# Will this change to a Trainium2 kernel pass its check?

The kernel runs 3 model parts in a row (ditl, santa, persimmon) on the 8 cores of one Trainium2 chip. It is written with Tile and Bass and kept as a source tree under src/, which a build step joins into one file. The check builds it, runs it in the instruction-level simulator with the race detector on, and compares the outputs with a reference. The source before the change passes.

## The change

~~~diff
--- a/src/common/env.py
+++ b/src/common/env.py
@@ -5,6 +5,7 @@
         self.tc, self.nc, self.ins, self.outs, self.arena = tc, tc.nc, ins, outs, arena
         self.sems = [[tc.alloc_semaphore(f"{e}{i}") for e in ENGINES] for i in range(2)]
         self.stream = self.consts = self.pid = None
+        self.later = []
         self.y0_all = self.nc.dram_tensor("y0_all", [8, 128, 1024], BF16)
         self.y1 = [self.nc.dram_tensor(f"y1_{g}", [4, 8, 48, 512], BF16) for g in range(2)]
 
--- a/src/common/exchange.py
+++ b/src/common/exchange.py
@@ -22,7 +22,7 @@
         to = peers[rank]
         cc.remote_dma(dst[rank], src, remote_sem=cc.sems[slot], pid=to.peer_pid, routing_id=to.peer_routing_id, dma_engine_mask=to.peer_dma_mask)
         if rank == 0 and sends:
-            cc.wait_inc(cc.sems[slot], sends * sum(p.peer_dma_mask.bit_count() for p in peers), acquire=[whole])
+            cc.wait_inc(cc.sems[slot], sends * sum(p.peer_dma_mask.bit_count() for p in peers), acquire=whole if isinstance(whole, list) else [whole])
 def from_core_7(env, cc, slot, dst, src):
     for arm in env.tc.SwitchCoreId([mybir.EngineType.Pool], n=128):
         rank = arm.logical % CORES
--- a/src/santa/ffn.py
+++ b/src/santa/ffn.py
@@ -24,12 +24,12 @@
         env.stream.go(nc.tensor)
         s.free(s.pe, h2s, *ws)
         s.free(s.act, getattr(m, f"hid{g}{part}"), m.cols)
-def down(env, m, g, nb, between=None):
+def down(env, m, g, nb, i, between=None):
     nc, a, hids = env.nc, env.arena, [getattr(m, f"hid{g}{i}") for i in range(4)]
     part = getattr(m, f"part{g}{nb % (4, 3)[g]}")
     ws = [env.stream.get(f"b_down{j}") for j in range(4)]
-    with section(env, f"b_down{g}{nb}", nb % 2) as s:
-        groups = Groups(env, s, (6, 7) if nb % 2 == 0 else (7, 6))
+    with section(env, f"b_down{g}{nb}", i % 2) as s:
+        groups = Groups(env, s, (6, 7) if i % 2 == 0 else (7, 6))
         for t in range(3):
             def matmuls(bank):
                 for k in range(cfg.HID):
@@ -43,23 +43,29 @@
         s.free(s.pe, *hids, *ws)
         s.free(s.act, part)
     return part
-def add_up(env, m, g, nb, which, b, stats=None):
-    nc, a, fold, rows = env.nc, env.arena, env.consts.fold, slice(64 * (nb // 2), 64 * (nb // 2) + 48)
-    z, ps, cols = getattr(m, f"z{nb}"), env.arena.bank(b), slice(nb % 2 * 512, nb % 2 * 512 + 512)
-    y, x1 = (m.ya, m.yb)[nb % 2], (m.x10, m.x11)[g]
-    with section(env, f"b_sum{g}{nb}", which) as s:
+def add_up(env, m, g, nbs, which, b, stats=None, go=False):
+    nc, a, pair = env.nc, env.arena, nbs[0] % 2
+    fold, ps, cols = env.consts.fold[:].rearrange("p t f -> p (t f)"), a.bank(b), slice(512 * pair, 512 * pair + 512)
+    zs, y, x1 = [getattr(m, f"z{nb}") for nb in nbs], (m.ya, m.yb)[pair], (m.x10, m.x11)[g]
+    rows = slice(0, 128) if len(nbs) == 2 else slice(64 * (nbs[0] // 2), 64 * (nbs[0] // 2) + 64)
+    with section(env, f"b_sum{g}{nbs[0]}", which) as s:
+        if len(nbs) == 2:
+            nc.tensor.matmul(ps, m.zeros[:], env.consts.blocks[0:1].rearrange("p b f -> p (b f)"), start=True, stop=False, skip_group_check=True)
         for t in range(3):
-            last = nc.tensor.matmul(ps[rows], fold[:, t, :], z[:, t, :], start=t == 0, stop=t == 2)
-        if g == 0 and nb == 3:
+            f = fold[:, 48 * t : min(48 * t + 64, 144)]
+            for nb, z in zip(nbs, zs):
+                at = 64 * (nb // 2)
+                last = nc.tensor.matmul(ps[at : at + f.shape[1]], f, z[:, t, :], start=t == 0 and len(nbs) == 1, stop=t == 2, skip_group_check=True)
+        if go:
             env.stream.go(nc.tensor)
         nc.vector.wait_ge(s.pe.sem, s.pe.up(last))
         n = s.dve.up(nc.vector.tensor_tensor(out=y[rows], in0=ps[rows], in1=x1[rows, cols], op=ADD))
         s.free(s.dve, *a.banks(b))
         if stats is not None:
             nc.vector.wait_ge(s.dve.sem, n)
-            s.dve.up(nc.vector.bn_stats(out=stats[rows, 6 * (nb % 2) : 6 * (nb % 2) + 6], in_=y[rows]))
+            s.dve.up(nc.vector.bn_stats(out=stats[rows, 6 * pair : 6 * pair + 6], in_=y[rows]))
             s.free(s.dve, stats)
-        s.free(s.pe, z, fold)
+        s.free(s.pe, *zs, env.consts.fold, *((m.zeros, env.consts.blocks) if len(nbs) == 2 else ()))
         s.free(s.dve, y, x1)
-    return y[rows]
+    return [y[64 * (nb // 2) : 64 * (nb // 2) + 48] for nb in nbs]
 
--- a/src/santa/layer.py
+++ b/src/santa/layer.py
@@ -83,78 +83,76 @@
         ffn.up(env, m, 1, 3, env.b_up)
         env.stream.pause()
         out.add_bias(env, m, 0, 4)
-def down(env, cc, slot, g, nb, between=None, then=None):
+def down(env, cc, slot, g, nb, i, between=None, then=None):
     m = env.santa
-    part = ffn.down(env, m, g, nb, between)
+    part = ffn.down(env, m, g, nb, i, between)
     if then:
         then(env)
     exchange.scatter(cc, slot, getattr(m, f"z{nb}")[:], part[:], "R (S i) t f -> S (R i) t f", i=16)
     env.stream.sent(part)
-def add_up(env, cc, slot, g, nb, which, b=None, later=None, sends=1):
-    m, dst, whole = env.santa, env.y1[g][nb], env.y1[g][nb - sends + 1 : nb + 1] if sends > 1 else env.y1[g][nb]
-    y = ffn.add_up(env, m, g, nb, which, 4 + nb % 2 if b is None else b, env.persimmon.work if g else None)
-    send = lambda: exchange.to_core_0(env, cc, slot, [dst[r] for r in range(8)], y, whole, sends)
-    send() if later is None else later.append(send)
+def add_up(env, cc, slot, g, nbs, which, b, later=None, go=False, wait=True, before=()):
+    waits = [*before, *nbs]
+    for i, (nb, y) in enumerate(zip(nbs, ffn.add_up(env, env.santa, g, nbs, which, b, env.persimmon.work if g else None, go))):
+        n = len(waits) if wait and i == len(nbs) - 1 else 0
+        send = lambda cc, nb=nb, y=y, n=n: exchange.to_core_0(env, cc, slot, [env.y1[g][nb][r] for r in range(8)], y, [env.y1[g][k] for k in waits], n)
+        send(cc) if later is None else later.append(send)
 def store(env, g, nb):
     cols = slice(nb * 512, (nb + 1) * 512)
     with exchange.on_core_0(env):
         env.nc.sync.dma_start(out=env.outs[1][384 * g : 384 * g + 384, cols].rearrange("(r i) f -> r i f", i=48), in_=env.y1[g][nb])
 def block_1(env):
     tc, m, stream = env.tc, env.santa, env.stream
-    landing = [m.z0[:], m.z1[:], m.z2[:], m.z3[:], env.y1[1][0:2]]
-    with tc.collective(replica_groups=ALL, shared_outs=landing, sems=6) as cc:
-        for nb in range(4):
-            down(env, cc, nb, 1, nb)
-            ditl.store(env, nb)
-            if nb:
-                persimmon.load_projection(env, nb - 1)
-            if nb > 1:
-                add_up(env, cc, 2 + nb, 1, nb - 2, nb % 2)
-def block_0(env):
-    tc, m, c, stream, later = env.tc, env.santa, env.persimmon, env.stream, []
-    with tc.collective(replica_groups=ALL, shared_outs=[c.hs[:], c.xr[:], env.y1[1][2:4], m.z0[:]], sems=5) as cc:
+    with tc.collective(replica_groups=ALL, shared_outs=[m.z0[:], m.z1[:], m.z2[:], m.z3[:]], sems=4) as cc:
+        for i, nb in enumerate(out.ORDER):
+            down(env, cc, i, 1, nb, i)
+            ditl.store(env, i)
+            if i:
+                persimmon.load_projection(env, i - 1)
         ffn.up(env, m, 0, 0, env.b_up)
         stream.pause()
         ditl.store(env, 4)
+        add_up(env, None, 1, 1, (0, 2), 1, 6, env.later)
+        add_up(env, None, 2, 1, (1, 3), 0, 7, env.later)
+def block_0(env):
+    tc, m, c, stream = env.tc, env.santa, env.persimmon, env.stream
+    with tc.collective(replica_groups=ALL, shared_outs=[c.hs[:], c.xr[:], env.y1[1][:, :, :, :], m.z0[:]], sems=5) as cc:
+        ffn.up(env, m, 0, 1, env.b_up, persimmon.level(env))
+        for send in env.later:
+            send(cc)
+        stream.pause()
         ditl.store(env, 5)
-        add_up(env, cc, 1, 1, 2, 1, 6, later)
-        ffn.up(env, m, 0, 1, env.b_up)
+        persimmon.load_values(env, (0,))
+        persimmon.norm(env)
+        persimmon.share(env, cc, 0, 4)
+        ffn.up(env, m, 0, 2, env.b_up)
         stream.pause()
-        persimmon.load_values(env, (0,))
         store(env, 1, 0)
-        add_up(env, cc, 2, 1, 3, 0, 7, later)
-        ffn.up(env, m, 0, 2, env.b_up, persimmon.level(env))
-        for send in later:
-            send()
+        store(env, 1, 2)
+        ffn.up(env, m, 0, 3, env.b_up)
         stream.pause()
         store(env, 1, 1)
-        persimmon.norm(env)
-        persimmon.share(env, cc, 0, 4)
-        ffn.up(env, m, 0, 3, env.b_up)
-        stream.pause()
-        store(env, 1, 2)
-        down(env, cc, 3, 0, 0, persimmon.project(env), persimmon.rotate)
+        down(env, cc, 3, 0, 0, 0, persimmon.project(env), persimmon.rotate)
         store(env, 1, 3)
         persimmon.load_values(env, (1, 2))
     landing = [m.z1[:], m.z2[:], m.z3[:], c.mixes[:], c.ys[:], env.y1[0][:, :, :, :]]
     with tc.collective(replica_groups=ALL, shared_outs=landing, sems=8) as cc:
-        down(env, cc, 0, 0, 1, persimmon.score(env))
+        down(env, cc, 0, 0, 2, 1, persimmon.score(env))
         persimmon.load_output(env)
         persimmon.maxima(env)
-        down(env, cc, 1, 0, 2, persimmon.exponents(env))
-        add_up(env, cc, 4, 0, 0, 1, sends=0)
-        down(env, cc, 2, 0, 3, persimmon.weigh(env))
+        down(env, cc, 1, 0, 1, 2, persimmon.exponents(env))
+        down(env, cc, 2, 0, 3, 3, persimmon.weigh(env))
         persimmon.weigh_rest(env)
         persimmon.mix(env, cc, 3)
-        add_up(env, cc, 4, 0, 1, 0, sends=2)
-        add_up(env, cc, 5, 0, 2, 1)
-        add_up(env, cc, 6, 0, 3, 0)
-        warm.up(env, 5, 3, 1)
+        add_up(env, cc, 4, 0, (0,), 0, 4, wait=False)
+        add_up(env, cc, 4, 0, (2,), 1, 5, before=(0,))
+        add_up(env, cc, 5, 0, (1,), 0, 4)
+        add_up(env, cc, 6, 0, (3,), 1, 5, go=True)
+        warm.up(env, 5, 3, 0)
         persimmon.output(env, cc, 7)
         store(env, 0, 0)
+        store(env, 0, 2)
         stream.pause()
         store(env, 0, 1)
-        store(env, 0, 2)
         store(env, 0, 3)
         stream.close()
         persimmon.finish(env)
--- a/src/santa/out.py
+++ b/src/santa/out.py
@@ -7,6 +7,7 @@
     bias.load(env.nc.sync, m.brow, halves)
 def build(env, m):
     nc, c = env.nc, env.consts
+    nc.vector.memset(m.zeros[:], 0.0)
     for lo in (0, 64):
         rows = slice(lo, lo + 64)
         wide = lambda t: t[rows, rows].unsqueeze(1).broadcast_to([64, 2, 64])
--- a/src/santa/plan.py
+++ b/src/santa/plan.py
@@ -32,6 +32,7 @@
     "mix1": ([128, 2, 384], BF16, A + 2 * KB),
     "pairs32": ([128, 128], F32, A + 27 * KB),
     "pairs16": ([128, 128], BF16, A + 27 * KB + 512),
+    "zeros": ([1, 128], BF16, A + 27 * KB + 768),
     **{f"po1{i}": ([128, 3, 512], BF16, SLOTS[5 + i // 2] + i % 2 * 3 * KB) for i in range(4)},
     **{f"po0{i}": ([128, 3, 512], BF16, A + (18, 21, 28, 31)[i] * KB) for i in range(4)},
     **{f"zo{g}{i}": ([128, 3, 512], BF16, SLOTS[8 + 2 * g + i // 2] + i % 2 * 3 * KB) for g in range(2) for i in range(4)},
~~~

## Review

The diff changes the wait in exchange.to_core_0 so that its argument whole can be a list of y1 parts, and moves sends between collectives. This look at src/common/exchange.py, from the second hunk, asks how the sends, semaphores and waits of to_core_0 and scatter are set.

~~~text
$ cat -n src/common/exchange.py | sed -n '1,60p'
1	from contextlib import contextmanager
2	from concourse import mybir
3	from concourse.replica_groups import get_cc_xor_peer_info
4	from src.common.types import CORES
5	class Due:
6	    total = {}
7	def _land(cc, slot, inc, wait, acquire, sources=()):
8	    key = (id(cc), slot)
9	    Due.total[key] = Due.total.get(key, 0) + inc
10	    if wait:
11	        cc.wait_inc(cc.sems[slot], Due.total.pop(key), acquire=acquire if isinstance(acquire, list) else [acquire], acquire_for_writing=list(sources))
12	def gather(cc, slot, dst, src, pattern, wait=True, acquire=None):
13	    inc = cc.remote_dma_broadcast_einops(dst, src, remote_sem=cc.sems[slot], repeat=pattern)
14	    _land(cc, slot, inc, wait, dst if acquire is None else acquire)
15	def scatter(cc, slot, dst, src, pattern, wait=True, acquire=None, **sizes):
16	    inc = cc.remote_dma_broadcast_einops(dst, src, remote_sem=cc.sems[slot], rearrange=pattern, sizes=sizes or None)
17	    _land(cc, slot, inc, wait, dst if acquire is None else acquire)
18	def to_core_0(env, cc, slot, dst, src, whole, sends=1):
19	    for arm in env.tc.SwitchCoreId([mybir.EngineType.Pool], n=128):
20	        rank = arm.logical % CORES
21	        peers = [get_cc_xor_peer_info(arm.logical - rank + r, r, node_id_4=arm.node_id_4) for r in range(CORES)]
22	        to = peers[rank]
23	        cc.remote_dma(dst[rank], src, remote_sem=cc.sems[slot], pid=to.peer_pid, routing_id=to.peer_routing_id, dma_engine_mask=to.peer_dma_mask)
24	        if rank == 0 and sends:
25	            cc.wait_inc(cc.sems[slot], sends * sum(p.peer_dma_mask.bit_count() for p in peers), acquire=[whole])
26	def from_core_7(env, cc, slot, dst, src):
27	    for arm in env.tc.SwitchCoreId([mybir.EngineType.Pool], n=128):
28	        rank = arm.logical % CORES
29	        peers = [get_cc_xor_peer_info(arm.logical - rank + 7, 7 ^ r, node_id_4=arm.node_id_4) for r in range(CORES)]
30	        for r, to in enumerate(peers if rank == 7 else ()):
31	            cc.remote_dma(dst, src(r), remote_sem=cc.sems[slot], pid=to.peer_pid, routing_id=to.peer_routing_id, dma_engine_mask=to.peer_dma_mask)
32	        cc.wait_inc(cc.sems[slot], peers[rank].peer_dma_mask.bit_count(), acquire=[dst])
33	@contextmanager
34	def on_core_0(env):
35	    with env.tc.If(env.pid == 0):
36	        yield
~~~

In to_core_0, rank 0 alone waits, for sends times the summed bit counts of the peers' DMA masks, and the sender's source is not acquired there. From the diff's second ffn.py hunk, this look asks which PSUM bank groups and semaphore sections down and add_up use.

~~~text
$ cat -n src/santa/ffn.py | sed -n '1,70p'
1	from src.common.groups import Groups
2	from src.common.section import section
3	from src.common.types import ACT, ADD
4	from src.santa import config as cfg
5	def gelu(env, m, s, g, n, bank, bias):
6	    out = getattr(m, f"hid{g}{n // 2}")[:, n % 2, :].rearrange("p (t s i) -> p s t i", t=3, s=8)
7	    return env.nc.scalar.activation(out, bank[:, 0:384].rearrange("p (s t i) -> p s t i", s=8, t=3), ACT.Gelu_apprx_tanh, bias=m.cols[:, bias + n : bias + n + 1])
8	def up(env, m, g, part, bias, between=None):
9	    nc, a, h2s = env.nc, env.arena, (m.h2s0, m.h2s1)[g]
10	    ws = [env.stream.get(f"b_up{j}") for j in range(4)]
11	    with section(env, f"b_up{g}{part}", part % 2) as s:
12	        groups = Groups(env, s, (4, 5))
13	        for n in (2 * part, 2 * part + 1):
14	            def matmuls(bank):
15	                for k in range(cfg.KT):
16	                    last = nc.tensor.matmul(bank[:, 0:384], ws[k // 4][:, k % 4, n * 128 : (n + 1) * 128], h2s[:, :, k, :], start=k == 0, stop=k == cfg.KT - 1)
17	                return last
18	            groups.run(matmuls, (nc.scalar, s.act, lambda bank: [gelu(env, m, s, g, n, bank, bias)]))
19	            s.free(s.act, a.psum[4 + n % 2])
20	            if between and n % 2 == 0:
21	                between(s)
22	        if g == 0 and part == 3:
23	            nc.scalar.preload_act_table(ACT.Exp)
24	        env.stream.go(nc.tensor)
25	        s.free(s.pe, h2s, *ws)
26	        s.free(s.act, getattr(m, f"hid{g}{part}"), m.cols)
27	def down(env, m, g, nb, between=None):
28	    nc, a, hids = env.nc, env.arena, [getattr(m, f"hid{g}{i}") for i in range(4)]
29	    part = getattr(m, f"part{g}{nb % (4, 3)[g]}")
30	    ws = [env.stream.get(f"b_down{j}") for j in range(4)]
31	    with section(env, f"b_down{g}{nb}", nb % 2) as s:
32	        groups = Groups(env, s, (6, 7) if nb % 2 == 0 else (7, 6))
33	        for t in range(3):
34	            def matmuls(bank):
35	                for k in range(cfg.HID):
36	                    last = nc.tensor.matmul(bank, hids[k // 2][:, k % 2, t * 128 : (t + 1) * 128], ws[k // 2][:, k % 2, nb * 512 : (nb + 1) * 512], start=k == 0, stop=k == cfg.HID - 1)
37	                return last
38	            groups.run(matmuls, (nc.scalar, s.act, lambda bank: [nc.scalar.copy(part[:, t, :], bank)]))
39	            if between:
40	                between(s, t)
41	            s.free(s.act, a.psum[groups.banks[t % 2]])
42	        env.stream.go(nc.tensor)
43	        s.free(s.pe, *hids, *ws)
44	        s.free(s.act, part)
45	    return part
46	def add_up(env, m, g, nb, which, b, stats=None):
47	    nc, a, fold, rows = env.nc, env.arena, env.consts.fold, slice(64 * (nb // 2), 64 * (nb // 2) + 48)
48	    z, ps, cols = getattr(m, f"z{nb}"), env.arena.bank(b), slice(nb % 2 * 512, nb % 2 * 512 + 512)
49	    y, x1 = (m.ya, m.yb)[nb % 2], (m.x10, m.x11)[g]
50	    with section(env, f"b_sum{g}{nb}", which) as s:
51	        for t in range(3):
52	            last = nc.tensor.matmul(ps[rows], fold[:, t, :], z[:, t, :], start=t == 0, stop=t == 2)
53	        if g == 0 and nb == 3:
54	            env.stream.go(nc.tensor)
55	        nc.vector.wait_ge(s.pe.sem, s.pe.up(last))
56	        n = s.dve.up(nc.vector.tensor_tensor(out=y[rows], in0=ps[rows], in1=x1[rows, cols], op=ADD))
57	        s.free(s.dve, *a.banks(b))
58	        if stats is not None:
59	            nc.vector.wait_ge(s.dve.sem, n)
60	            s.dve.up(nc.vector.bn_stats(out=stats[rows, 6 * (nb % 2) : 6 * (nb % 2) + 6], in_=y[rows]))
61	            s.free(s.dve, stats)
62	        s.free(s.pe, z, fold)
63	        s.free(s.dve, y, x1)
64	    return y[rows]
~~~

Beside ffn.py, the layer.py hunk of the diff reorders block_1 and block_0. This look asks what order of sections, banks, sends and stream pauses stands above the changed functions.

~~~text
$ cat -n src/santa/layer.py | sed -n '1,80p'
1	from src.common import exchange, warm
2	from src.common.section import section
3	from src.common.types import ALL
4	from src.ditl import layer as ditl
5	from src.persimmon import layer as persimmon
6	from src.persimmon import weights as persimmon_weights
7	from src.santa import attention, ffn, fold, ln, out, plan, qkv, weights
8	def load(env):
9	    env.santa = env.arena.table("b", plan.TABLE)
10	    env.pack_b = fold.load(env, env.santa)
11	    out.build(env, env.santa)
12	def early(env):
13	    nc, m = env.nc, env.santa
14	    env.pack_b.turn(nc, env.arena.bank(3), env.consts.ident)
15	    fold.bias(env, m)
16	    weights.out(env)
17	    persimmon_weights.keys(env, (1, 2))
18	def give(cc, slot, m, g, i):
19	    nb = out.ORDER[i]
20	    zs = [getattr(m, f"zo{g}{n}")[:] for n in out.ORDER[i - 1 : i + 1]] if i % 2 else None
21	    exchange.scatter(cc, slot + i // 2, getattr(m, f"zo{g}{nb}")[:], getattr(m, f"po{g}{nb}")[:], "R (S i) t f -> S (R i) t f", i=16, wait=i % 2 == 1, acquire=zs)
22	def attention_half(env):
23	    tc, m, x, c = env.tc, env.santa, env.ditl.y, env.consts
24	    landing = [m.xs0[:], m.xs1[:], m.kvs[:]] + [getattr(m, f"zo1{n}")[:] for n in range(4)]
25	    with tc.collective(replica_groups=ALL, shared_outs=landing, sems=5) as cc:
26	        warm.up(env, 2, 7)
27	        ln.first(env, m, x)
28	        exchange.gather(cc, 0, m.xs1[:], m.xt[:, 1], "R p k i -> S p R k i")
29	        env.pack_b.out(env.nc, m.cols[:], "b_q", "b_m")
30	        fold.bias_out(env, m)
31	        qkv.keys_values(env, m)
32	        exchange.gather(cc, 1, m.kvs[:], m.kv[:], "R p k t -> S p R k t")
33	        exchange.gather(cc, 2, m.xs0[:], m.xt[:, 0], "R p k i -> S p R k i")
34	        out.load(env, m)
35	        persimmon.load(env)
36	        env.stream.behind(m.xt, m.kv)
37	        weights.up(env, range(4))
38	        persimmon_weights.keys(env, (0,))
39	        warm.up(env, 24, 3)
40	        qkv.later(env, m)
41	        attention.run(env, m, out.Products(env, m, 1, (1, 3)))
42	        for i in range(4):
43	            give(cc, 3, m, 1, i)
44	    at = {name: env.pack_b.at[name][0] for name in env.pack_b.at}
45	    env.b_up, gains = at["b_up"], (at["g_m"], at["b_m"])
46	    landing = [getattr(m, f"zo0{n}")[:] for n in range(4)] + [m.h2s1[:], m.h2s0[:], env.y0_all[:, :, :]]
47	    with tc.collective(replica_groups=ALL, shared_outs=landing, sems=5) as cc:
48	        rest, one, two = out.Products(env, m, 0, (1, 3, 6, 7)), ln.Second(env, m, 1, c.power3), ln.Second(env, m, 0, c.power4)
49	        out.products(env, rest, 3, 1)
50	        out.sums(env, m, 1, 0, x, 0)
51	        out.products(env, rest, 3, 1)
52	        with section(env, "b_ln2", 0) as s:
53	            out.add(env, m, s, 1, 1, x)
54	            one.spread(s)
55	            turns = iter((2, 2, 2, 0))
56	            one.level(s, lambda: rest.run(s, next(turns), dve=False))
57	            env.nc.tensor.wait_ge(s.dve.sem, s.dve.n)
58	            one.turn(s, gains)
59	        exchange.gather(cc, 2, m.h2s1[:], m.h21[:], "R p k i -> S p R k i")
60	        env.stream.behind(m.h21)
61	        weights.down(env, (0, 1))
62	        persimmon.coefficients(env)
63	        persimmon.turn_keys(env, range(12), 0)
64	        out.add_bias(env, m, 1, 6, hold_pool=True)
65	        for i in range(4):
66	            give(cc, 0, m, 0, i)
67	        env.stream.behind(*(getattr(m, f"po0{n}") for n in range(4)))
68	        weights.down(env, (2, 3))
69	        ffn.up(env, m, 1, 0, env.b_up)
70	        env.stream.pause()
71	        ffn.up(env, m, 1, 1, env.b_up)
72	        env.stream.pause()
73	        out.sums(env, m, 0, 0, x, 0)
74	        ditl.finish(env, cc, 4)
75	        with section(env, "b_ln2b", 1) as s:
76	            out.add(env, m, s, 0, 1, x)
77	            two.spread(s)
78	        ffn.up(env, m, 1, 2, env.b_up, two.level)
79	        env.stream.pause()
80	        with section(env, "b_ln2c", 1) as s:
~~~

The plan.py hunk places zeros at A plus 27 KB plus 768 bytes, beside pairs16. This look asks who else lies there, and where z0 to z3, ya, yb, x10 and x11 lie.

~~~text
$ cat -n src/santa/plan.py | sed -n '1,75p'
1	from src.common.types import BF16, F32, KB
2	A = 4 * KB
3	T = A + 196 * KB
4	SLOTS = [A + (100 + 8 * i) * KB for i in range(12)]
5	TABLE = {
6	    "wf": ([128, 8, 512], BF16, A + 44 * KB),
7	    "ga": ([128, 2, 2, 8], BF16, A + 58 * KB + 512),
8	    "ga32": ([128, 2, 2, 8], F32, A + 58 * KB + 576),
9	    "fold": ([128, 2, 256], F32, A + 59 * KB),
10	    "rows": ([44, 128], BF16, A + 43 * KB),
11	    "cols": ([128, 44], F32, T + 6688),
12	    "bias": ([128, 4], F32, T + 6880),
13	    "work": ([128, 64], F32, A + 8 * KB),
14	    "brow": ([128, 1024], BF16, A),
15	    "xn": ([128, 1024], BF16, A + 6 * KB),
16	    "xt": ([128, 2, 8, 48], BF16, A + 40 * KB),
17	    "xs0": ([128, 8, 8, 48], BF16, A + 12 * KB),
18	    "xs1": ([128, 8, 8, 48], BF16, A + 18 * KB),
19	    "kv": ([128, 2, 96], BF16, A + 42 * KB),
20	    "kvs": ([128, 8, 2, 96], BF16, A + 64 * KB),
21	    "q": ([128, 2, 768], BF16, A + 28 * KB),
22	    "kt": ([128, 768], BF16, A + 31 * KB),
23	    "vt": ([128, 768], BF16, A + 32 * KB + 512),
24	    "v": ([128, 6, 128], BF16, A + 34 * KB),
25	    "p": ([128, 3, 768], BF16, A + 18 * KB),
26	    "pt": ([128, 2, 768], BF16, A + 24 * KB),
27	    "mixq": ([128, 2, 128], BF16, A + 52 * KB),
28	    "nm": ([128, 12], F32, A + 52 * KB + 512),
29	    "sums": ([128, 12], F32, A + 52 * KB + 576),
30	    "rec": ([128, 12], F32, A + 52 * KB + 640),
31	    "mix0": ([128, 2, 384], BF16, A + 3 * KB + 512),
32	    "mix1": ([128, 2, 384], BF16, A + 2 * KB),
33	    "pairs32": ([128, 128], F32, A + 27 * KB),
34	    "pairs16": ([128, 128], BF16, A + 27 * KB + 512),
35	    **{f"po1{i}": ([128, 3, 512], BF16, SLOTS[5 + i // 2] + i % 2 * 3 * KB) for i in range(4)},
36	    **{f"po0{i}": ([128, 3, 512], BF16, A + (18, 21, 28, 31)[i] * KB) for i in range(4)},
37	    **{f"zo{g}{i}": ([128, 3, 512], BF16, SLOTS[8 + 2 * g + i // 2] + i % 2 * 3 * KB) for g in range(2) for i in range(4)},
38	    "x11": ([128, 1024], F32, A + 12 * KB),
39	    "x10": ([128, 1024], F32, A + 16 * KB),
40	    "xn21": ([128, 1024], BF16, A + 36 * KB),
41	    "xn20": ([128, 1024], BF16, A + 2 * KB),
42	    "h21": ([128, 16, 48], BF16, A + 24 * KB),
43	    "h20": ([128, 16, 48], BF16, A + 25 * KB + 512),
44	    "h2s1": ([128, 8, 16, 48], BF16, A + 40 * KB),
45	    "h2s0": ([128, 8, 16, 48], BF16, A + 52 * KB),
46	    **{f"hid{g}{i}": ([128, 2, 384], BF16, A + (28 + 6 * g) * KB + 1536 * i) for g in range(2) for i in range(4)},
47	    **{f"part1{i}": ([128, 3, 512], BF16, (A + 20 * KB, SLOTS[11], SLOTS[11] + 3 * KB)[i]) for i in range(3)},
48	    **{f"part0{i}": ([128, 3, 512], BF16, A + (52 + 3 * i) * KB) for i in range(4)},
49	    **{f"z{i}": ([128, 3, 512], BF16, A + (64 + 3 * i) * KB) for i in range(4)},
50	    "ya": ([128, 512], BF16, A + 5 * KB),
51	    "yb": ([128, 512], BF16, A + 6 * KB),
52	}
~~~

In plan.py zeros fills A plus 27 KB plus 768 to A plus 28 KB, after pairs16; z0 to z3 lie from A plus 64 KB, ya at A plus 5 KB. This look asks which tiles of the persimmon plan lie on those bytes.

~~~text
$ grep -rnE 'KB\b|\bA = |\bT = ' src/persimmon
src/persimmon/plan.py:1:from src.common.types import BF16, F32, KB
src/persimmon/plan.py:2:A = 4 * KB
src/persimmon/plan.py:3:T = A + 196 * KB
src/persimmon/plan.py:5:    "xn": ([128, 1024], BF16, A + 34 * KB),
src/persimmon/plan.py:6:    "h": ([128, 16, 48], BF16, A + 38 * KB),
src/persimmon/plan.py:7:    "hs": ([128, 16, 48], BF16, A + 40 * KB),
src/persimmon/plan.py:10:    "qd": ([48, 4, 2, 64], BF16, A + 3 * KB),
src/persimmon/plan.py:11:    "v": ([48, 4, 64], BF16, A + 39 * KB + 512),
src/persimmon/plan.py:12:    "rot": ([48, 2, 4, 64], F32, A + 26 * KB),
src/persimmon/plan.py:13:    "t2": ([48, 2, 4, 64], F32, A + 10 * KB),
src/persimmon/plan.py:14:    "sel": ([128, 192, 8], F32, A + 40 * KB),
src/persimmon/plan.py:15:    "px": ([128, 24, 9, 8], BF16, A + 46 * KB),
src/persimmon/plan.py:16:    "rec": ([128, 192], F32, A + 50 * KB),
src/persimmon/plan.py:17:    "u": ([128, 192], BF16, A + 51 * KB),
src/persimmon/plan.py:18:    "vp": ([64, 192], F32, A + 34 * KB),
src/persimmon/plan.py:19:    "mixes": ([128, 8, 2, 48], BF16, A + 36 * KB + 512),
src/persimmon/plan.py:20:    "ys": ([48, 8, 256], BF16, A + 20 * KB),
src/persimmon/plan.py:29:    "e9": ([128, 24, 9], F32, A + 34 * KB + 768),
src/persimmon/plan.py:30:    "small": ([128, 4, 32], F32, A + 35 * KB + 608),
src/persimmon/plan.py:31:    "mix": ([128, 2, 48], BF16, A + 9 * KB + 256),
src/persimmon/plan.py:32:    "gb": ([128, 2, 16], BF16, A + 9 * KB + 448),
src/persimmon/plan.py:33:    "gains": ([48, 2, 64], BF16, A + 9 * KB + 512),
src/persimmon/plan.py:34:    "angle": ([48, 2, 16], BF16, A + 9 * KB + 768),
src/persimmon/plan.py:36:    "sf": ([48, 2, 32], F32, A + 8 * KB + 512),
src/persimmon/plan.py:37:    "work": ([128, 32], F32, A + 8 * KB + 768),
src/persimmon/plan.py:39:    "ss": ([48, 24], F32, A + 9 * KB),
~~~

ffn.py reads consts.fold as flat columns and the diff feeds consts.blocks to the zero matmul. This look asks how fold, blocks, the arena's banks and table, and the sections' free and semaphores are set in src/common.

~~~text
$ grep -rnE 'fold|blocks|def |\.sems|KB\b|memset' src/common
src/common/tokens.py:3:def own_rows(x, pid):
src/common/tokens.py:5:def all_rows(out):
src/common/norm.py:2:def stats(nc, s, x, work, i):
src/common/norm.py:4:def normalise(nc, s, out, x, work, groups, eps, minus_half, power, rows=slice(0, 128), idle=lambda count, n: None):
src/common/norm.py:18:def square(nc, s, w, groups):
src/common/norm.py:25:def level(nc, s, out, x, w, groups, eps, minus_half, power, pairs, bank, idle=lambda: None):
src/common/norm.py:45:def chunks(x):
src/common/norm.py:47:def places(env, first, n):
src/common/norm.py:49:def turn(nc, s, banks, cols, ident, ready):
src/common/warm.py:2:def one(env, bank):
src/common/warm.py:4:    return env.nc.tensor.matmul(env.arena.bank(bank), c.ones[:], c.blocks[:].rearrange("p b f -> p (b f)"), start=True, stop=True)
src/common/warm.py:5:def pace(env, bank):
src/common/warm.py:6:    def f(count, n):
src/common/warm.py:11:def up(env, n, bank, which=0):
src/common/warm.py:17:        s.free(s.pe, c.ones, c.blocks, *env.arena.banks(bank))
src/common/bias.py:1:def load(eng, rows, vectors):
src/common/bias.py:4:def start(nc, bank, ones, rows, i, cols, stop=False):
src/common/section.py:4:    def __init__(self, sem):
src/common/section.py:6:    def up(self, inst, by=1):
src/common/section.py:11:    def __init__(self, sems, done):
src/common/section.py:15:    def free(self, count, *tensors, at=None):
src/common/section.py:18:def section(env, name, which=0):
src/common/section.py:20:    s = Section(env.sems[which], done)
src/common/arena.py:1:from src.common.types import F32, KB, P
src/common/arena.py:2:SLAB = 207 * KB
src/common/arena.py:5:    def __init__(self, nc, stack):
src/common/arena.py:12:    def place(self, name, shape, dtype, at):
src/common/arena.py:18:    def table(self, layer, rows):
src/common/arena.py:23:    def bank(self, i, n=1):
src/common/arena.py:25:    def banks(self, *which):
src/common/groups.py:2:    def __init__(self, env, s, banks):
src/common/groups.py:5:    def run(self, matmuls, *outs):
src/common/stream.py:1:from src.common.types import BF16, KB
src/common/stream.py:2:SLOT = 8 * KB
src/common/stream.py:4:RING = 104 * KB
src/common/stream.py:5:CACHE = 80 * KB
src/common/stream.py:7:    def __init__(self, env):
src/common/stream.py:9:        self.sems = [env.tc.alloc_semaphore(f"slot{i}") for i in range(SLOTS + 3)]
src/common/stream.py:12:    def behind(self, *sources):
src/common/stream.py:17:    def sent(self, source):
(83 lines in all)
~~~

The persimmon grep shows rot at A plus 26 KB, which reaches zeros in time of rotate; the printed lines of the common grep gave no definition of blocks or fold. From the out.py hunk, this look asks what ORDER is, and whether rows 48 to 63 and 112 to 127 of x11 are written.

~~~text
$ cat -n src/santa/out.py | sed -n '1,80p'
1	from src.common import bias
2	from src.common.section import section
3	from src.common.types import ADD
4	ORDER = (0, 2, 1, 3)
5	def load(env, m):
6	    halves = [env.ins[name][h : h + 1024] for name in ("santa_b_o", "santa_b_down") for h in (0, 1024)]
7	    bias.load(env.nc.sync, m.brow, halves)
8	def build(env, m):
9	    nc, c = env.nc, env.consts
10	    for lo in (0, 64):
11	        rows = slice(lo, lo + 64)
12	        wide = lambda t: t[rows, rows].unsqueeze(1).broadcast_to([64, 2, 64])
13	        nc.vector.tensor_scalar_mul(m.pairs32[rows].rearrange("p (b f) -> p b f", b=2), wide(c.ident32), 0.5)
14	        nc.vector.tensor_copy(m.pairs16[rows].rearrange("p (b f) -> p b f", b=2), wide(c.ident))
15	class Products:
16	    def __init__(self, env, m, g, banks):
17	        self.env, self.m, self.g, self.banks, self.at, self.busy = env, m, g, banks, 0, {}
18	    def run(self, s, n, dve=True):
19	        nc, m, g, w, mix = self.env.nc, self.m, self.g, self.env.stream.get("b_o"), (self.m.mix0, self.m.mix1)[self.g]
20	        for _ in range(n):
21	            nb, j, b = ORDER[self.at // 3], self.at % 3, self.banks[self.at % len(self.banks)]
22	            count, value, before = self.busy.get(b, (None, 0, None))
23	            if before is s:
24	                nc.tensor.wait_ge(count.sem, value)
25	            bank, part = self.env.arena.bank(b), getattr(m, f"po{g}{nb}")
26	            for h in range(2):
27	                last = nc.tensor.matmul(bank, mix[:, h, 128 * j : 128 * j + 128], w[:, h, 512 * nb : 512 * nb + 512], start=h == 0, stop=h == 1)
28	            eng, count, copy = ((nc.scalar, s.act, nc.scalar.copy), (nc.vector, s.dve, nc.vector.tensor_copy))[self.at % 2 and dve]
29	            eng.wait_ge(s.pe.sem, s.pe.up(last))
30	            self.busy[b] = (count, count.up(copy(part[:, j, :], bank)), s)
31	            s.free(count, part, self.env.arena.psum[b])
32	            self.at += 1
33	        s.free(s.pe, mix, w)
34	def products(env, p, n, which):
35	    with section(env, "b_out", which) as s:
36	        p.run(s, n)
37	def add(env, m, s, g, pair, x):
38	    nc, c, b = env.nc, env.consts, 4 + 2 * (1 - g) + pair
39	    ps, own, cols = env.arena.bank(b), slice(64 * g, 64 * g + 64), slice(512 * pair, 512 * pair + 512)
40	    nc.tensor.matmul(ps, m.pairs16[own], x[own, cols], start=True, stop=False, skip_group_check=True)
41	    halves = [(h, slice(64 * h, 64 * h + 48)) for h in range(2)]
42	    for h, rows in halves:
43	        nc.tensor.matmul(ps[rows], c.ones[32 * h : 32 * h + 1, 0:48], m.brow[32 * h : 32 * h + 1, cols], start=False, stop=False, skip_group_check=True)
44	    zs = [getattr(m, f"zo{g}{pair + 2 * h}") for h in range(2)]
45	    for t in range(3):
46	        for h, rows in halves:
47	            last = nc.tensor.matmul(ps[rows], c.fold[:, t, :], zs[h][:, t, :], start=False, stop=t == 2, skip_group_check=True)
48	    nc.vector.wait_ge(s.pe.sem, s.pe.up(last))
49	    n = s.dve.up(nc.vector.bn_stats(out=work(m, g)[:, 6 * pair : 6 * pair + 6], in_=ps))
50	    nc.scalar.wait_ge(s.dve.sem, n)
51	    x1 = (m.x10, m.x11)[g]
52	    s.act.up(nc.scalar.copy(x1[:, cols], ps))
53	    s.free(s.pe, m.pairs16, x, m.brow, c.ones, c.fold, *zs)
54	    s.free(s.dve, m.work)
55	    s.free(s.act, x1, *env.arena.banks(b))
56	def work(m, g):
57	    return m.work[:, 32 * g : 32 * g + 32]
58	def sums(env, m, g, pair, x, which):
59	    with section(env, "b_x1", which) as s:
60	        add(env, m, s, g, pair, x)
61	def add_bias(env, m, g, first, hold_pool=False):
62	    nc, a, c, x1 = env.nc, env.arena, env.consts, (m.x10, m.x11)[g]
63	    with section(env, "b_bd", 0) as s:
64	        for pair in range(2):
65	            b, cols = first + pair, slice(512 * pair, 512 * pair + 512)
66	            for h in range(2):
67	                p = slice(64 + 32 * h, 65 + 32 * h)
68	                last = nc.tensor.matmul(a.bank(b)[64 * h : 64 * h + 64], c.ones[p, 0:64], m.brow[p, cols], start=True, stop=True)
69	            nc.vector.wait_ge(s.pe.sem, s.pe.up(last))
70	            s.dve.up(nc.vector.tensor_tensor(out=x1[:, cols], in0=a.bank(b), in1=x1[:, cols], op=ADD))
71	            s.free(s.dve, *a.banks(b))
72	        if hold_pool:
73	            nc.gpsimd.wait_ge(s.pe.sem, s.pe.n)
74	        s.free(s.pe, m.brow, c.ones)
75	        s.free(s.dve, x1)
~~~

The layer.py hunk moves persimmon.level, norm, load_values and share. This look at the persimmon layer asks which slots those calls use, and what reads ya and yb.

~~~text
$ cat -n src/persimmon/layer.py | sed -n '1,80p'
1	from src.common import consts, exchange
2	from src.persimmon import keys, ln, out, plan, prepare, proj, scores, softmax, values, weights
3	from src.persimmon import rotate as turns
4	def load(env):
5	    m = env.persimmon = env.arena.table("c", plan.TABLE)
6	    prepare.load(env, m)
7	def coefficients(env):
8	    for t in (env.santa.ya, env.santa.yb, env.persimmon.work):
9	        env.nc.gpsimd.memset(t[:], 1.0)
10	    prepare.coefficients(env, env.persimmon)
11	    consts.ready_pool(env)
12	def turn_keys(env, ns, which):
13	    keys.turn(env, env.persimmon, ns, which)
14	def load_projection(env, i):
15	    weights.projection(env, i)
16	def load_values(env, js):
17	    weights.values(env, js)
18	def load_output(env):
19	    weights.out(env)
20	def level(env):
21	    m = env.santa
22	    return lambda s: ln.level(env, env.persimmon, s, (m.ya, m.yb), m.pairs32)
23	def norm(env):
24	    ln.run(env, env.persimmon)
25	def share(env, cc, slot, slot2):
26	    m, ys = env.persimmon, (env.santa.ya, env.santa.yb)
27	    exchange.from_core_7(env, cc, slot, m.hs[:], lambda r: m.h[:])
28	    exchange.from_core_7(env, cc, slot2, m.xr[:], lambda r: ys[r // 2 % 2][64 * (r // 4) : 64 * (r // 4) + 48, (r % 2) * 256 : (r % 2 + 1) * 256])
29	def project(env):
30	    return lambda s, t: proj.run(env, env.persimmon, s) if t == 0 else None
31	def rotate(env):
32	    turns.run(env, env.persimmon)
33	    out.base(env, env.persimmon)
34	def score(env):
35	    def step(s, t):
36	        if t == 1:
37	            turns.place(env, env.persimmon, s)
38	        for j in ((), (0,), (1, 2))[t]:
39	            scores.part(env, env.persimmon, s, j)
40	    return step
41	def maxima(env):
42	    softmax.maxima(env, env.persimmon)
43	def exponents(env):
44	    return lambda s, t: softmax.exponents(env, env.persimmon, s) if t == 0 else None
45	def weigh(env):
46	    softmax.spread(env, env.persimmon)
47	    def step(s, t):
48	        m = env.persimmon
49	        values.sums(env, m, s) if t == 0 else values.part(env, m, s, t - 1)
50	    return step
51	def weigh_rest(env):
52	    values.finish(env, env.persimmon)
53	def mix(env, cc, slot):
54	    exchange.gather(cc, slot, env.persimmon.mixes[:], env.persimmon.mix[:], "R p k t -> S p R k t")
55	def output(env, cc, slot):
56	    m = env.persimmon
57	    out.run(env, m)
58	    exchange.to_core_0(env, cc, slot, [m.ys[:, r, :] for r in range(8)], m.y[:], m.ys[:])
59	def finish(env):
60	    with exchange.on_core_0(env):
61	        env.nc.sync.dma_start(out=env.outs[2][:, :], in_=env.persimmon.ys[:].rearrange("p r f -> p (r f)"))
~~~

The diff passes blocks, fold and later through env and changes the section numbers. This look asks where blocks, fold, ones and pairs are defined and used, and which tiles are placed from A plus 24 KB to A plus 27 KB.

~~~text
$ grep -rnE 'blocks|fold\b|\.fold|"ones|"pairs|A \+ 27|A \+ 2[4-7] \* KB|\(2[4-7], ' src
src/ditl/layer.py:39:        qkv.fold(env, m, 1)
src/ditl/attention.py:29:        return nc.vector.tensor_tensor(out=out, in0=src, in1=c.blocks[free : free + 64], op=MUL)
src/ditl/attention.py:81:        s.free(s.pe, m.q, m.k, m.v, m.pt, m.mw, m.mixq, c.ident, c.ones, c.blocks, *env.arena.banks(*range(8)))
src/ditl/attention.py:82:        s.free(s.dve, m.q, m.mw, m.mx, m.rec, m.mixq, c.blocks, *env.arena.banks(6, 7))
src/ditl/ffn.py:5:from src.santa import fold
src/ditl/ffn.py:33:    fold.weights(env, env.santa)
src/ditl/ffn.py:48:            for k in range(24, 32):
src/ditl/qkv.py:14:def fold(env, m, which):
src/ditl/qkv.py:16:    with section(env, "a_fold", which) as s:
src/ditl/out.py:32:        s.free(s.pe, m.xn, c.ident, c.ones, c.blocks, *a.banks(2, 7))
src/common/warm.py:4:    return env.nc.tensor.matmul(env.arena.bank(bank), c.ones[:], c.blocks[:].rearrange("p b f -> p (b f)"), start=True, stop=True)
src/common/warm.py:17:        s.free(s.pe, c.ones, c.blocks, *env.arena.banks(bank))
src/common/consts.py:6:    "ones": ([P, P], BF16, 256),
src/common/consts.py:7:    "blocks": ([P, 4, P], BF16, 512),
src/common/consts.py:11:    "ones32": ([P, P], F32, 2560),
src/common/consts.py:14:    "fold": ([P, 3, 48], BF16, 3168),
src/common/consts.py:18:    "pairs": ([48, 24], F32, 3648),
src/common/consts.py:38:            pick(out=c.blocks[lo : lo + 64, b, :], in_=c.ones[lo : lo + 64, :], pattern=[[0, P]], compare_op=eq, fill=0.0, base=-b, channel_multiplier=1)
src/common/consts.py:42:    nc.gpsimd.memset(c.fold[:], 0.0)
src/common/consts.py:52:        nc.vector.tensor_copy(c.fold[:, t, 16 * t : 16 * t + 16], c.sixteen[:])
src/santa/layer.py:7:from src.santa import attention, ffn, fold, ln, out, plan, qkv, weights
src/santa/layer.py:10:    env.pack_b = fold.load(env, env.santa)
src/santa/layer.py:15:    fold.bias(env, m)
src/santa/layer.py:30:        fold.bias_out(env, m)
src/santa/plan.py:9:    "fold": ([128, 2, 256], F32, A + 59 * KB),
src/santa/plan.py:26:    "pt": ([128, 2, 768], BF16, A + 24 * KB),
src/santa/plan.py:33:    "pairs32": ([128, 128], F32, A + 27 * KB),
src/santa/plan.py:34:    "pairs16": ([128, 128], BF16, A + 27 * KB + 512),
src/santa/plan.py:42:    "h21": ([128, 16, 48], BF16, A + 24 * KB),
src/santa/plan.py:43:    "h20": ([128, 16, 48], BF16, A + 25 * KB + 512),
src/santa/fold.py:15:    with section(env, "b_fold", 1) as s:
src/santa/fold.py:23:                n = s.dve.up(nc.vector.tensor_scalar_mul(view(m.fold[:, i, :]), w2, m.ga32[:, 0, 1, k : k + 1]))
src/santa/fold.py:25:                s.dve.up(nc.vector.scalar_tensor_tensor(out=view(m.wf[:, k, 256 * i : 256 * i + 256]), in0=w1, scalar=m.ga32[:, 0, 0, k : k + 1], in1=view(m.fold[:, i, :]), op0=MUL, op1=ADD))
src/santa/fold.py:26:        s.free(s.dve, m.ga, m.ga32, m.fold, m.wf, wkv, wq)
src/santa/ln.py:21:        s.free(s.pe, c.ident, m.xn, c.ones, c.blocks, *a.banks(7))
src/santa/ffn.py:47:    nc, a, fold, rows = env.nc, env.arena, env.consts.fold, slice(64 * (nb // 2), 64 * (nb // 2) + 48)
src/santa/ffn.py:52:            last = nc.tensor.matmul(ps[rows], fold[:, t, :], z[:, t, :], start=t == 0, stop=t == 2)
src/santa/ffn.py:62:        s.free(s.pe, z, fold)
src/santa/out.py:47:            last = nc.tensor.matmul(ps[rows], c.fold[:, t, :], zs[h][:, t, :], start=False, stop=t == 2, skip_group_check=True)
src/santa/out.py:53:    s.free(s.pe, m.pairs16, x, m.brow, c.ones, c.fold, *zs)
(42 lines in all)
~~~

out.py and consts.py lines show 128 rows of x11 written and zero fold columns at 48 to 63; persimmon rotate is after zeros. In the last collective, ya is written for (2) before the wait that covers the send of ya (0); the rows differ, 64 to 127 against 0 to 47. This look asks how the libraries release a remote_dma source.

~~~text
$ grep -rnE 'def remote_dma|def wait_inc|acquire_for_writing|release_src|def _remote|shared_outs' lib/concourse
(library or docs, not printed)
~~~

The grep pointed to lib/concourse/tile.py lines 629 to 755 for the contract of shared_outs and acquire_for_writing. This look asks what a wait covers, and whether a source is protected from a later write before its send completes.

~~~text
$ cat -n lib/concourse/tile.py | sed -n '622,700p'
(library or docs, not printed)
~~~

Beside the contract at lines 622 to 700, the same grep pointed to wait_inc from line 727 to 801 of lib/concourse/tile.py. This look asks what that wait orders, which declared ranges acquire may name, and how writers of a source are held.

~~~text
$ cat -n lib/concourse/tile.py | sed -n '727,805p'
(library or docs, not printed)
~~~

Which banks and section numbers persimmon.level and ln.run use stays open. The lines of tile.py show how sources and arrivals are ordered. This step is to find out whether the changed kernel passes with the unread tables left open.

## Verdict

1. The change orders the down blocks by ORDER (0, 2, 1, 3), merges the sums of group 1 in pairs, all now in block_1 (those of parts 2 and 3 were in block_0), and issues their sends in block_0.
2. PSUM rows: the zero matmul starts all 128 rows. A single sum starts 64 rows at t=0. consts.py:42 and 52 make the extra columns of fold zero. out.py:52 and 70 write all rows of x1. No unwritten row is read.
3. Sources: ya for (2,) is written before the wait for (0,), but in rows 64 to 127, while the send of (0,) reads rows 0 to 47. Besides, exchange.py:23 gives no local_sem, and tile.py:632-636 has Tile track such a send's completion, so the write does not need the slot's arrival wait. No cycle is seen.
4. Counts: slots 1 and 2 of block_0 and slot 4 of the last collective each take two sends and one wait with n=2; slots 5 and 6 take one. The acquire lists name both y1 parts.
5. z0: s.free after the block_1 sum precedes block_0, which lands z0 again.
6. zeros ends at A+28 KB. h20 ends at A+27 KB, q and po02 begin at A+28 KB; rot at A+26 KB overlaps, but rotate comes after the last use. The ditl table was not read, so this is open for it.
7. Open: the banks and sections of ln.level and ln.run, and the ring of semaphores. Section numbers by i keep the old alternation in down. This risk weighs most, and likely comes out harmless.

Forecast: passes.

## The check

~~~text
tile_stack_ditl_santa_persimmon.py: 50 modules, 2010 lines
Relative error of output 0 in the simulator: 2.409e-03
Relative error of output 1 in the simulator: 4.862e-03
Relative error of output 2 in the simulator: 5.115e-03
1 passed
~~~

## What the pass rests on

The result shows that the changed kernel passes, with relative errors of 2.409e-03, 4.862e-03 and 5.115e-03. The wait of to_core_0 now acquires two y1 parts through one list. This step asks what the check reports if the list is cut to its last part, so that the first part of each pair is no longer acquired.

The wait on rank 0 in to_core_0 takes the list of y1 parts whose sends share a slot. It orders store(env, 1, 0) and store(env, 1, 1) in block_0, and store(env, 0, 0) in the last collective, behind the peers' arrivals. With the list cut to its last part, the sends and the count stay the same, but core 0 has no declared wait for the first part. The sync DMA that stores y1_1 part 0 to the output should then read DRAM that the peers' sends still write, or have not written.

~~~diff
--- a/src/common/exchange.py
+++ b/src/common/exchange.py
@@ -22,7 +22,7 @@
         to = peers[rank]
         cc.remote_dma(dst[rank], src, remote_sem=cc.sems[slot], pid=to.peer_pid, routing_id=to.peer_routing_id, dma_engine_mask=to.peer_dma_mask)
         if rank == 0 and sends:
-            cc.wait_inc(cc.sems[slot], sends * sum(p.peer_dma_mask.bit_count() for p in peers), acquire=whole if isinstance(whole, list) else [whole])
+            cc.wait_inc(cc.sems[slot], sends * sum(p.peer_dma_mask.bit_count() for p in peers), acquire=whole[-1:] if isinstance(whole, list) else [whole])
 def from_core_7(env, cc, slot, dst, src):
     for arm in env.tc.SwitchCoreId([mybir.EngineType.Pool], n=128):
         rank = arm.logical % CORES
~~~

The build likely succeeds. The run on core 0 then likely fails with a data race, RaceCondition, between a remote DMA write of y1_1 or y1_0 and the sync DMA that stores its first part.

~~~text
tile_stack_ditl_santa_persimmon.py: 50 modules, 2010 lines
E   concourse.bass_interp.WorkerFailure: Worker process crashed during simulation: 1 (exit code 1)
E   Worker 1 raised bass_rust.NonfiniteError: y1_1 has 147456 nan elements, 75%
E   caused by RuntimeError: in instruction I-5057: OpDebugInfo(OpDebugInfoData { op_name: None, tensorizer_id: None, filename: Some("tile_stack_ditl_santa_persimmon.py"), lineno: Some(1918), bass_funcname: Some("santa_layer__store"), kernel_name: Some("test_tile_stack_ditl_santa_persimmon:timed_kernel"), 
1 failed
~~~

## Why

In src/common/exchange.py, to_core_0 announces on core 0 one wait for the sends to y1 that share a slot, and the changed call acquires every y1 part they fill. The changed kernel passed. With the list cut to its last part, counts and sends unchanged, worker 1 (core 0) failed in store of src/santa/layer.py on y1_1; the message does not name the part. The try bears out the full list; the runs do not isolate the zeros tile, the section numbers or the merged sums. The try's forecast slipped on the failure's kind: it named RaceCondition, but the run raised NonfiniteError, 147456 nan elements, 75%. In these runs, a store of y1_1 met nan when the acquire lists left out a part, and the kernel passed where they covered every part.

Read before the verdict: src/common/exchange.py:1-60, src/santa/ffn.py:1-70, src/santa/layer.py:1-80, src/santa/plan.py:1-75, src/santa/out.py:1-80, src/persimmon/layer.py:1-80, lib/concourse/tile.py:622-700, lib/concourse/tile.py:727-805.
